# Will this change to a Trainium2 kernel pass its check?

The kernel runs 3 model parts in a row (llama1b, internvit, internlm) on the 8 cores of one Trainium2 chip. It is written with Tile and Bass and kept as a source tree under src/, which a build step joins into one file. The check builds it, runs it in the instruction-level simulator with the race detector on, and compares the outputs with a reference. The source before the change passes.

## The change

~~~diff
--- a/src/common/lanes.py
+++ b/src/common/lanes.py
@@ -5,6 +5,8 @@
         ins.then_inc(self.sem, 1)
         self.count += 1
         return self.sem, self.count
+    def settle(self):
+        self.wait((self.sem, self.count))
     def wait(self, *marks):
         for m in marks:
             if m is not None and self.seen.get(m[0].num, 0) < m[1]:
--- a/src/internlm/mlp.py
+++ b/src/internlm/mlp.py
@@ -26,6 +26,7 @@
     bu.free = e.at["hid3", half] = dve.mark(nc.vector.tensor_tensor(out=a.hid3T[:, 4 * half : 4 * half + 4, :], in0=bu.f[:, 0:384].rearrange("p (j n) -> p j n", j=4), in1=a.silu3[:, half].rearrange("p (j n) -> p j n", j=4), op=OP.mult))
 def clear(e):
     e.pool.wait(e.at["down"])
+    e.pool.settle()
     e.at["part4"] = e.pool.mark(e.nc.gpsimd.memset(e.arena.part4[96:128, :], 0.0))
     e.pool.wait(e.at["part4"])
 def down(e, side):
--- a/src/internvit/front.py
+++ b/src/internvit/front.py
@@ -20,6 +20,7 @@
 def ones(e):
     nc, a, pool = e.nc, e.arena, e.pool
     pool.wait(e.at["hTB free"])
+    pool.settle()
     for t, lo, value in ((a.q2T, 64, 0.0), (a.k2T, 64, 0.0)):
         pool.wait(pool.mark(nc.gpsimd.memset(t[lo:128], value)))
     pool.wait(pool.mark(nc.gpsimd.memset(a.k2T[64:65], 1.0)))
--- a/src/llama/front.py
+++ b/src/llama/front.py
@@ -50,19 +50,20 @@
     e.at["qk", t] = act.mark(nc.scalar.activation(out=a.qk[:, t % 2], in_=b.f[:, 0:320], func=AF.Copy, scale=rs))
     b.free = e.at["v", t] = act.mark(nc.scalar.activation(out=a.v[:, t, 0:64], in_=b.f[:, 320:384], func=AF.Copy, scale=rs))
 def rotary(e, t):
-    nc, a, pe, dve, pool = e.nc, e.arena, e.pe, e.dve, e.pool
-    qk, ra, rb, out = a.qk[:, t % 2], a.rot_a, a.rot_b, a.turned[:, t % 2]
+    nc, a, dve, pool = e.nc, e.arena, e.dve, e.pool
+    qk, ra, rb = a.qk[:, t % 2], a.rot_a, a.rot_b
     cos, sin = (a.trig[:, i, t, :] for i in range(2))
     pool.wait(e.at["qk", t], e.at["trig", t], e.at.get(("turned", t - 1)))
     nc.gpsimd.tensor_tensor(out=rb[:, :, 0:32], in0=qk[:, :, 32:64], in1=sin.unsqueeze(1).broadcast_to([128, 5, 32]), op=OP.mult)
-    crossed = pool.mark(nc.gpsimd.tensor_tensor(out=rb[:, :, 32:64], in0=qk[:, :, 0:32], in1=sin.unsqueeze(1).broadcast_to([128, 5, 32]), op=OP.mult))
+    e.at["crossed", t] = pool.mark(nc.gpsimd.tensor_tensor(out=rb[:, :, 32:64], in0=qk[:, :, 0:32], in1=sin.unsqueeze(1).broadcast_to([128, 5, 32]), op=OP.mult))
     dve.wait(e.at["qk", t], e.at["trig", t], e.at.get(("turned", t - 1)))
-    straight = dve.mark(nc.vector.tensor_tensor(out=ra[:].rearrange("p h (a n) -> p h a n", a=2), in0=qk.rearrange("p h (a n) -> p h a n", a=2), in1=cos.unsqueeze(1).unsqueeze(1).broadcast_to([128, 5, 2, 32]), op=OP.mult))
-    dve.wait(straight, crossed, e.at.get(("qkT", t - 2)))
+    e.at["straight", t] = dve.mark(nc.vector.tensor_tensor(out=ra[:].rearrange("p h (a n) -> p h a n", a=2), in0=qk.rearrange("p h (a n) -> p h a n", a=2), in1=cos.unsqueeze(1).unsqueeze(1).broadcast_to([128, 5, 2, 32]), op=OP.mult))
+def heads(e, t):
+    nc, a, pe, dve = e.nc, e.arena, e.pe, e.dve
+    ra, rb, out = a.rot_a, a.rot_b, a.turned[:, t % 2]
+    dve.wait(e.at["straight", t], e.at["crossed", t], e.at.get(("qkT", t - 2)))
     nc.vector.tensor_tensor(out=out[:, :, 0:32], in0=ra[:, :, 0:32], in1=rb[:, :, 0:32], op=OP.subtract)
     e.at["turned", t] = dve.mark(nc.vector.tensor_tensor(out=out[:, :, 32:64], in0=ra[:, :, 32:64], in1=rb[:, :, 32:64], op=OP.add))
-def heads(e, t):
-    nc, a, pe, dve = e.nc, e.arena, e.pe, e.dve
     b = e.banks.next(pe)
     pe.wait(e.at["turned", t])
     for h in range(5):
--- a/src/llama/middle.py
+++ b/src/llama/middle.py
@@ -7,6 +7,7 @@
     nc, a = e.nc, e.arena
     gate = e.gate("own", [a.own])
     e.pool.wait(e.at["pick"], e.at["fills"])
+    e.pool.settle()
     e.at["x1_zero"] = e.pool.mark(nc.gpsimd.memset(a.x1[32:64, :], 0.0))
     e.pool.wait(e.at["x1_zero"])
     e.sp.wait(e.at["fills"])
@@ -37,15 +38,18 @@
     act.wait(ready)
     act.wait(act.mark(nc.scalar.activation(out=out, in_=x, func=AF.Ln, scale=1.0 / 2048, bias=e.arena.eps[rw, :])))
     return act.mark(nc.scalar.activation(out=out, in_=out, func=AF.Exp, scale=-0.5))
-def spread(e, half):
-    nc, a, pe, act, dve = e.nc, e.arena, e.pe, e.act, e.dve
+def scale(e, half):
+    nc, a, act, dve = e.nc, e.arena, e.act, e.dve
     rw = slice(64 * half, 64 * half + 48)
     rs = a.small[rw, 45:46]
     before = e.at.get(("columns", half - 1))
     act.wait(e.at["rs1", half], before)
     dve.wait(e.at["rs1", half], before)
-    left = act.mark(nc.scalar.activation(out=a.xn[rw, 0:1024], in_=a.x1[rw, 0:1024], func=AF.Copy, scale=rs))
-    right = dve.mark(nc.vector.tensor_scalar(out=a.xn[rw, 1024:2048], in0=a.x1[rw, 1024:2048], scalar1=rs, scalar2=None, op0=OP.mult))
+    e.at["left1", half] = act.mark(nc.scalar.activation(out=a.xn[rw, 0:1024], in_=a.x1[rw, 0:1024], func=AF.Copy, scale=rs))
+    e.at["right1", half] = dve.mark(nc.vector.tensor_scalar(out=a.xn[rw, 1024:2048], in0=a.x1[rw, 1024:2048], scalar1=rs, scalar2=None, op0=OP.mult))
+def spread(e, half):
+    nc, a, dve = e.nc, e.arena, e.dve
+    rw = slice(64 * half, 64 * half + 48)
     g = gain(e, "llama1b_g_m")
     dve.wait(e.at["llama1b_g_m"])
     def evacuate(b, k0, turned):
@@ -53,8 +57,8 @@
         return dve.mark(nc.vector.tensor_tensor(
             out=a.hs[:, half, k0 : k0 + 8, :], in0=b.b[:].rearrange("p (k n) -> p k n", k=8)[:, :, 0:48],
             in1=g[:, k0 : k0 + 8].unsqueeze(2).broadcast_to([128, 8, 48]), op=OP.mult))
-    last = rows.columns(e, a.xn, rw, 16, [left, right], evacuate)
-    e.at["columns", half] = (pe.sem, pe.count)
+    last = rows.columns(e, a.xn, rw, 16, [e.at["left1", half], e.at["right1", half]], evacuate)
+    e.at["columns", half] = (e.pe.sem, e.pe.count)
     dst = a.hTB if half else a.hTA
     e.exchange.send(f"h{half}", dst[:], a.hs[:, half].rearrange("p k n -> p (k n)"), [dst, a.hs], [last], repeat="R p f -> S p R f")
 
--- a/src/llama/tail.py
+++ b/src/llama/tail.py
@@ -12,6 +12,7 @@
     e.exchange.send(f"l{half}", a.recvL[:, lo:hi, :], a.partL[:, lo:hi, :], [a.recvL, a.partL], [e.at["left", hi, q] for q in range(2)], rearrange="R (S i) t n -> S (R i) t n", i=16)
 def clear(e):
     e.pool.wait(e.at["columns", 1])
+    e.pool.settle()
     e.at["y0 clear"] = e.pool.mark(e.nc.gpsimd.memset(e.arena.y0[32:64, 0:1024], 0.0))
     e.pool.wait(e.at["y0 clear"])
 def sum_left(e, half):
--- a/src/schedule.py
+++ b/src/schedule.py
@@ -14,12 +14,14 @@
 from src.internvit import tail as iv_tail
 from src.llama import attention, front, middle, mlp, plan, tail
 STEPS = {"F": front.turn, "Q": front.project, "R": front.rotary, "H": front.heads, "S": attention.scores, "D": attention.maxima, "M": attention.max_rows,
-         "T": attention.weights, "V": attention.values, "X": attention.mix_columns, "W": attention.output}
-FIRST = "F0 Q0 R0 F1 Q1 R1 F2 H0 S0 D0 Q2 R2 H1 M0 S1 D1 T0 H2 S2 V0 X0 D2 M1 T1 W0 V1 X1 M2 T2 W1 V2 X2 F3 W2"
-SECOND = "F4 Q3 R3 F5 Q4 R4 A0 H3 Q5 R5 S3 D3 B0 H4 M3 T3 H5 S4 V3 X3 D4 W3 M4 T4 S5 V4 X4 D5 W4 M5 T5 V5 X5 W5"
+         "T": attention.weights, "V": attention.values, "X": attention.mix_columns, "W": attention.output,
+         "A": middle.residual, "E": middle.scale, "B": middle.spread}
+ATTEND1 = """
+    F0 Q0 F1 R0 F2 Q1 H0 F3 S0 R1 D0 Q2 H1 F4 R2 M0 S1 D1 Q3 H2 T0 M1 S2 V0 T1 Q4 R3 D2 H3 V1 M2 X0 S3 D3 T2 F5 V2 X1 R4 W0 X2 W1 W2 M3
+    Q5 H4 R5 T3 H5 S4 D4 A0 V3 M4 E0 S5 D5 T4 B0 X3 M5 V4 T5 W3 X4 V5 W4 X5 W5"""
 IV = {"S": iv_attention.scores, "D": iv_attention.maxima, "M": iv_attention.max_rows, "T": iv_attention.weights, "V": iv_attention.values, "X": iv_attention.mix_columns, "W": iv_attention.output,
       "R": tail.right, "N": iv_middle.norm, "P": iv_middle.spread}
-ATTEND = "S0 D0 S1 D1 M0 R4 T0 M1 S2 V0 X0 D2 T1 W0 S3 M2 V1 X1 D3 T2 W1 S4 M3 V2 X2 D4 T3 W2 N0 M4 V3 X3 T4 W3 P0 V4 X4 W4 R5 R6"
+ATTEND2 = "S0 D0 S1 D1 M0 R4 T0 M1 S2 V0 X0 D2 T1 W0 S3 M2 V1 X1 D3 T2 W1 S4 M3 V2 X2 D4 T3 W2 N0 M4 V3 X3 T4 W3 P0 V4 X4 W4 R5 R6"
 def run(tc, ins, outs):
     e = Env(tc, ins, outs)
     nc, a = tc.nc, e.arena
@@ -61,22 +63,16 @@
     front.trig(e, 1)
     consts.fill(e)
     front.trig(e, 2)
-    for step in FIRST.split():
+    for step in ATTEND1.split():
         STEPS[step[0]](e, int(step[1]))
+        if step in ("F0", "F1", "F2"):
+            front.trig(e, 3 + int(step[1]))
         if step == "F1":
             consts.load_biases(e)
             consts.load_gains(e, [n for n in consts.GAINS if n != "llama1b_g_a"], e.nc.sync)
-        if step in ("F0", "F1", "F2"):
-            front.trig(e, 3 + int(step[1]))
-    middle.own(e, pid)
-    consts.turn_biases(e)
-    for step in SECOND.split():
-        if step == "A0":
-            middle.residual(e, 0)
-        elif step == "B0":
-            middle.spread(e, 0)
-        else:
-            STEPS[step[0]](e, int(step[1]))
+        if step == "W0":
+            middle.own(e, pid)
+            consts.turn_biases(e)
     through = [(lane.sem, lane.count) for lane in (e.pe, e.act, e.dve, e.pool)]
     e.stream.join(12, *through)
     e.stream.join(13, *through)
@@ -85,6 +81,7 @@
         mlp.hidden(e, 0, j)
         if j == 2:
             middle.residual(e, 1)
+            middle.scale(e, 1)
         if j == 3:
             middle.spread(e, 1)
     for j in range(8):
@@ -121,7 +118,7 @@
     a = e.arena
     iv_front.project(e, 1)
     iv_front.value_rows(e)
-    for step in ATTEND.split():
+    for step in ATTEND2.split():
         IV[step[0]](e, int(step[1]))
         if step in ("R4", "R5", "R6"):
             i = int(step[1])
~~~

## Review

The diff reorders rotary, heads and the first attention schedule, and adds Lane.settle beside several memsets. This look opens src/llama/front.py around the rotary hunk: which tiles do rotary and heads write, which of them are single buffers, and what waits protect rot_a, rot_b, qk and turned before the change?

~~~text
$ cat -n src/llama/front.py | sed -n '1,80p'
1	from src.common.consts import gain
2	from src.common.norm import inv_sqrt
3	from src.common.names import AF, F32, OP
4	from src.llama.plan import view
5	def trig(e, t):
6	    a = e.arena
7	    gate = e.gate(f"trig{t}", [a.trig])
8	    for i, name in enumerate(("cos", "sin")):
9	        e.nc.scalar.dma_start(out=a.trig[:, i, t], in_=e.ins["llama1b_" + name][128 * t : 128 * t + 128, :]).then_inc(gate.sem, 16)
10	        e.at["trig", t] = gate.raise_by(16)
11	def turn(e, t):
12	    nc, a, pe, act, dve = e.nc, e.arena, e.pe, e.act, e.dve
13	    key = ("x", t)
14	    x = e.stream.tensor(key)[:, 0:2048]
15	    block, loaded = x.rearrange("p (f k) -> p k f", k=16), e.stream.mark[key]
16	    g = gain(e, "llama1b_g_a")
17	    for h in range(2):
18	        b = e.banks.next(pe)
19	        pe.wait(loaded, e.at["ident"])
20	        for k in range(8):
21	            ins = nc.tensor.transpose(out=b.b[:, 128 * k : 128 * k + 128], in_=block[:, 8 * h + k, :], identity=a.ident[:])
22	        turned = pe.mark(ins)
23	        dve.wait(turned, e.at["llama1b_g_a"], e.at.get(("qkv", t - 2)))
24	        b.free = e.at["xT", t, h] = dve.mark(nc.vector.tensor_tensor(
25	            out=a.xT[:, t % 2, 8 * h : 8 * h + 8, :], in0=b.b[:].rearrange("p (k n) -> p k n", n=128),
26	            in1=g[:, 8 * h : 8 * h + 8].unsqueeze(2).broadcast_to([128, 8, 128]), op=OP.mult))
27	    act.wait(loaded)
28	    ss, rs = a.small[:, t : t + 1], a.small[:, 8 + t : 9 + t]
29	    squared = act.mark(nc.scalar.activation(out=a.junk[:], in_=x, func=AF.Square, accum_out=ss))
30	    e.stream.release(key, turned, squared)
31	    e.at["rs", t] = inv_sqrt(e, rs, ss, 1.0 / 2048, squared)
32	def project(e, t):
33	    nc, a, pe, act = e.nc, e.arena, e.pe, e.act
34	    b = e.banks.next(pe)
35	    wq = view(e.stream.tensor("w_q"), [16, 256])
36	    wkv = view(e.stream.tensor("w_kv"), [2, 16, 64])
37	    pe.wait(e.stream.mark["w_q"])
38	    for k in range(16):
39	        pe.wait(e.at["xT", t, k // 8])
40	        nc.tensor.matmul(out=b.f[:, 0:256], lhsT=a.xT[:, t % 2, k, :], rhs=wq[:, k, :], start=k == 0, stop=k == 15)
41	    pe.wait(e.stream.mark["w_kv"])
42	    for k in range(16):
43	        ins = nc.tensor.matmul(out=b.f[:, 256:384], lhsT=a.xT[:, t % 2, k, :], rhs=wkv[:, :, k, :], start=k == 0, stop=k == 15)
44	    e.at["qkv", t] = pe.mark(ins)
45	    if t == 5:
46	        e.stream.release("w_q", e.at["qkv", t])
47	        e.stream.release("w_kv", e.at["qkv", t])
48	    act.wait(e.at["qkv", t], e.at["rs", t], e.at.get(("turned", t - 2)))
49	    rs = a.small[:, 8 + t : 9 + t]
50	    e.at["qk", t] = act.mark(nc.scalar.activation(out=a.qk[:, t % 2], in_=b.f[:, 0:320], func=AF.Copy, scale=rs))
51	    b.free = e.at["v", t] = act.mark(nc.scalar.activation(out=a.v[:, t, 0:64], in_=b.f[:, 320:384], func=AF.Copy, scale=rs))
52	def rotary(e, t):
53	    nc, a, pe, dve, pool = e.nc, e.arena, e.pe, e.dve, e.pool
54	    qk, ra, rb, out = a.qk[:, t % 2], a.rot_a, a.rot_b, a.turned[:, t % 2]
55	    cos, sin = (a.trig[:, i, t, :] for i in range(2))
56	    pool.wait(e.at["qk", t], e.at["trig", t], e.at.get(("turned", t - 1)))
57	    nc.gpsimd.tensor_tensor(out=rb[:, :, 0:32], in0=qk[:, :, 32:64], in1=sin.unsqueeze(1).broadcast_to([128, 5, 32]), op=OP.mult)
58	    crossed = pool.mark(nc.gpsimd.tensor_tensor(out=rb[:, :, 32:64], in0=qk[:, :, 0:32], in1=sin.unsqueeze(1).broadcast_to([128, 5, 32]), op=OP.mult))
59	    dve.wait(e.at["qk", t], e.at["trig", t], e.at.get(("turned", t - 1)))
60	    straight = dve.mark(nc.vector.tensor_tensor(out=ra[:].rearrange("p h (a n) -> p h a n", a=2), in0=qk.rearrange("p h (a n) -> p h a n", a=2), in1=cos.unsqueeze(1).unsqueeze(1).broadcast_to([128, 5, 2, 32]), op=OP.mult))
61	    dve.wait(straight, crossed, e.at.get(("qkT", t - 2)))
62	    nc.vector.tensor_tensor(out=out[:, :, 0:32], in0=ra[:, :, 0:32], in1=rb[:, :, 0:32], op=OP.subtract)
63	    e.at["turned", t] = dve.mark(nc.vector.tensor_tensor(out=out[:, :, 32:64], in0=ra[:, :, 32:64], in1=rb[:, :, 32:64], op=OP.add))
64	def heads(e, t):
65	    nc, a, pe, dve = e.nc, e.arena, e.pe, e.dve
66	    b = e.banks.next(pe)
67	    pe.wait(e.at["turned", t])
68	    for h in range(5):
69	        ins = nc.tensor.transpose(out=b.b[0:64, 128 * h : 128 * h + 128], in_=a.turned[:, t % 2, h, :], identity=a.ident[:])
70	    e.at["qkT", t] = pe.mark(ins)
71	    here = slice(128 * t, 128 * t + 128)
72	    dve.wait(e.at["qkT", t])
73	    nc.vector.tensor_copy(out=a.qT[0:64, :, here], in_=b.b[0:64, 0:512].rearrange("p (h n) -> p h n", h=4))
74	    b.free = e.at["heads", t] = dve.mark(nc.vector.tensor_copy(out=a.kT[0:64, here], in_=b.b[0:64, 512:640]))
~~~

It showed rot_a and rot_b as single buffers, guarded by the mark turned of t-1 (lines 56, 59), while xT, qk and turned alternate by t % 2; in the new order each H precedes the next R. The moved middle.own and the added settle remain. This look asks, from the middle.py hunk, what own waits for and writes, and which marks residual, scale and spread need.

~~~text
$ cat -n src/llama/middle.py | sed -n '1,66p'
1	from src.common import rows
2	from src.common.consts import gain
3	from src.common.names import AF, AXIS, OP
4	from src.common.norm import inv_sqrt
5	from concourse import bass
6	def own(e, pid):
7	    nc, a = e.nc, e.arena
8	    gate = e.gate("own", [a.own])
9	    e.pool.wait(e.at["pick"], e.at["fills"])
10	    e.at["x1_zero"] = e.pool.mark(nc.gpsimd.memset(a.x1[32:64, :], 0.0))
11	    e.pool.wait(e.at["x1_zero"])
12	    e.sp.wait(e.at["fills"])
13	    for t in range(6):
14	        r = rows.first_row(t)
15	        nc.sync.dma_start(out=a.own[r : r + 16, :], in_=e.ins["llama1b_x"][bass.ds(pid * 16 + 128 * t, 16), :]).then_inc(gate.sem, 16)
16	        e.at["own"] = gate.raise_by(16)
17	def residual(e, half):
18	    nc, a, pe, act, dve = e.nc, e.arena, e.pe, e.act, e.dve
19	    rw = slice(64 * half, 64 * half + 48)
20	    recv = a.recvB if half else a.recvA
21	    pe.wait(*(e.at[f"o{3 * half + s}", "got"] for s in range(3)), e.at["pick"])
22	    dve.wait(e.at["own"], e.at["pick"], e.at["x1_zero"])
23	    sq = a.small[rw, 40:44]
24	    for q in range(4):
25	        cols = slice(512 * q, 512 * q + 512)
26	        b = e.banks.next(pe)
27	        dve.wait(rows.gather(e, b, [(3 * half + s, recv[:, s, cols]) for s in range(3)]))
28	        b.free = dve.mark(nc.vector.tensor_tensor(out=a.x1[rw, cols], in0=b.f[rw, :], in1=a.own[rw, cols], op=OP.add))
29	        act.wait(b.free)
30	        squared = act.mark(nc.scalar.activation(out=a.junk[rw, cols], in_=a.x1[rw, cols], func=AF.Square, accum_out=sq[:, q : q + 1]))
31	    e.at["sum", half] = (pe.sem, pe.count)
32	    dve.wait(squared)
33	    total = dve.mark(nc.vector.tensor_reduce(out=a.small[rw, 44:45], in_=sq, axis=AXIS.X, op=OP.add))
34	    e.at["rs1", half] = inv_sqrt_rows(e, a.small[rw, 45:46], a.small[rw, 44:45], rw, total)
35	def inv_sqrt_rows(e, out, x, rw, ready):
36	    nc, act = e.nc, e.act
37	    act.wait(ready)
38	    act.wait(act.mark(nc.scalar.activation(out=out, in_=x, func=AF.Ln, scale=1.0 / 2048, bias=e.arena.eps[rw, :])))
39	    return act.mark(nc.scalar.activation(out=out, in_=out, func=AF.Exp, scale=-0.5))
40	def spread(e, half):
41	    nc, a, pe, act, dve = e.nc, e.arena, e.pe, e.act, e.dve
42	    rw = slice(64 * half, 64 * half + 48)
43	    rs = a.small[rw, 45:46]
44	    before = e.at.get(("columns", half - 1))
45	    act.wait(e.at["rs1", half], before)
46	    dve.wait(e.at["rs1", half], before)
47	    left = act.mark(nc.scalar.activation(out=a.xn[rw, 0:1024], in_=a.x1[rw, 0:1024], func=AF.Copy, scale=rs))
48	    right = dve.mark(nc.vector.tensor_scalar(out=a.xn[rw, 1024:2048], in0=a.x1[rw, 1024:2048], scalar1=rs, scalar2=None, op0=OP.mult))
49	    g = gain(e, "llama1b_g_m")
50	    dve.wait(e.at["llama1b_g_m"])
51	    def evacuate(b, k0, turned):
52	        dve.wait(turned)
53	        return dve.mark(nc.vector.tensor_tensor(
54	            out=a.hs[:, half, k0 : k0 + 8, :], in0=b.b[:].rearrange("p (k n) -> p k n", k=8)[:, :, 0:48],
55	            in1=g[:, k0 : k0 + 8].unsqueeze(2).broadcast_to([128, 8, 48]), op=OP.mult))
56	    last = rows.columns(e, a.xn, rw, 16, [left, right], evacuate)
57	    e.at["columns", half] = (pe.sem, pe.count)
58	    dst = a.hTB if half else a.hTA
59	    e.exchange.send(f"h{half}", dst[:], a.hs[:, half].rearrange("p k n -> p (k n)"), [dst, a.hs], [last], repeat="R p f -> S p R f")
~~~

It showed that own clears x1 rows 32:64 after pool has waited for pick and fills, and loads a.own after sp has waited for fills (lines 9-15), and that scale would write xn after rs1. own now follows W0, ahead of F-free steps such as Q5 and H4. This look asks where the tiles named in the diff are placed.

~~~text
$ grep -rnE '\b(x1|own|xn|rot_a|rot_b|xT|turned|junk|part4|q2T|y0|recvA|hs|hTA)\b.*=.*(tile|place|alloc|sbuf|at\(|tensor\(|over|view)|class Arena|def (place|tile|gather|columns|fill|gate)\b|"(x1|own|xn)"' src
src/llama/tail.py:25:        b.free = e.at["y0", half, q] = dve.mark(nc.vector.tensor_tensor(out=a.y0[rw, cols], in0=b.f[rw, :], in1=a.x1[rw, cols], op=OP.add))
src/llama/front.py:24:        b.free = e.at["xT", t, h] = dve.mark(nc.vector.tensor_tensor(
src/llama/front.py:63:    e.at["turned", t] = dve.mark(nc.vector.tensor_tensor(out=out[:, :, 32:64], in0=ra[:, :, 32:64], in1=rb[:, :, 32:64], op=OP.add))
src/llama/middle.py:8:    gate = e.gate("own", [a.own])
src/llama/middle.py:16:        e.at["own"] = gate.raise_by(16)
src/llama/middle.py:22:    dve.wait(e.at["own"], e.at["pick"], e.at["x1_zero"])
src/internvit/norms.py:32:            e.at["turned"] = dve.mark(nc.vector.tensor_tensor(out=out, in0=out, in1=wide(b), op=OP.add))
src/schedule.py:27:    y0, y1, y2 = (nc.dram_tensor(n, s, BF) for n, s in (("y0_all", [8, 112, 2048]), ("y1_all", [8, 112, 1024]), ("y2_all", [8, 16, 2048])))
src/common/arena.py:16:    "x1": (TOP + 2592, [128, 2048], F32),
src/common/arena.py:17:    "own": (TOP + 10784, [128, 2048], BF),
src/common/arena.py:19:    "xn": (TOP + 14880, [128, 2048], BF),
src/common/arena.py:80:class Arena:
src/common/rows.py:4:def gather(e, bank, pieces, base=()):
src/common/rows.py:14:def columns(e, src, rows, blocks, ready, evacuate):
src/common/consts.py:38:def fill(e):
src/common/env.py:18:    def gate(self, name, tensors):
src/common/exchange.py:44:        e.at[name, "own"] = own.raise_by(16)
src/build.py:181:    def place(name):
~~~

It located the placement in src/common/arena.py: x1 at TOP + 2592, own at TOP + 10784, xn at TOP + 14880. This look reads that table: which tiles share bytes with x1, own and xn, and so might still be read by the later Q5 or H5 steps after own has run?

~~~text
$ cat -n src/common/arena.py | sed -n '1,80p'
1	from math import prod
2	from src.common.names import BF, F32
3	SLOT, SLOTS = 8192, 12
4	TOP = SLOT * SLOTS
5	PLAN = {
6	    "ident": (TOP, [128, 128], BF),
7	    "mask": (TOP + 256, [128, 128], BF),
8	    "pick": (TOP + 512, [128, 208], BF),
9	    "cols": (TOP + 928, [128, 8], F32),
10	    "gains": (TOP + 960, [128, 80], BF),
11	    "z": (TOP + 1312, [128, 2, 4, 65], BF),
12	    "small": (TOP + 2368, [128, 48], F32),
13	    "eps": (TOP + 2560, [128, 1], F32),
14	    "small2": (TOP + 112832, [128, 64], F32),
15	    "ones": (TOP + 113088, [128, 112], BF),
16	    "x1": (TOP + 2592, [128, 2048], F32),
17	    "own": (TOP + 10784, [128, 2048], BF),
18	    "y0": (TOP + 10784, [128, 2048], BF),
19	    "xn": (TOP + 14880, [128, 2048], BF),
20	    "junk": (TOP + 14880, [128, 2048], BF),
21	    "xn2": (TOP + 14880, [128, 1024], BF),
22	    "brow": (TOP + 16928, [33, 1024], BF),
23	    "hs": (TOP + 18976, [128, 2, 16, 48], BF),
24	    "vecrows": (TOP + 18976, [128, 128], BF),
25	    "hs2a": (TOP + 18976, [128, 8, 32], BF),
26	    "hs2b": (TOP + 19488, [128, 8, 48], BF),
27	    "hs3a": (TOP + 20256, [128, 8, 16], BF),
28	    "hs3b": (TOP + 20512, [128, 8, 64], BF),
29	    "hs4": (TOP + 21536, [128, 16, 16], BF),
30	    "hTA": (TOP + 22048, [128, 8, 768], BF),
31	    "silu": (TOP + 34336, [128, 2, 384], F32),
32	    "pT": (TOP + 37408, [128, 2, 6, 4, 128], BF),
33	    "part": (TOP + 49696, [128, 3, 2048], BF),
34	    "recvA": (TOP + 61984, [128, 3, 2048], BF),
35	    "recvB": (TOP + 74272, [128, 3, 2048], BF),
36	    "xT": (TOP + 86560, [128, 2, 16, 128], BF),
37	    "qT": (TOP + 94752, [128, 4, 768], BF),
38	    "kT": (TOP + 100896, [128, 768], BF),
39	    "v": (TOP + 102432, [128, 6, 65], BF),
40	    "qk": (TOP + 103232, [128, 2, 5, 64], F32),
41	    "rot_a": (TOP + 105792, [128, 5, 64], F32),
42	    "rot_b": (TOP + 107072, [128, 5, 64], F32),
43	    "turned": (TOP + 108352, [128, 2, 5, 64], BF),
44	    "trig": (TOP + 109632, [128, 3, 6, 32], BF),
45	    "mix": (TOP + 110784, [128, 2, 4, 64], BF),
46	    "mixT": (TOP + 111808, [128, 2, 2, 128], BF),
47	    "hTB": (TOP + 37408, [128, 8, 768], BF),
48	    "hid": (TOP + 49696, [128, 8, 768], BF),
49	    "partL": (TOP + 61984, [128, 5, 1024], BF),
50	    "recvL": (TOP + 72224, [128, 5, 1024], BF),
51	    "recvR": (TOP + 22048, [128, 7, 1024], BF),
52	    "flat": (TOP + 91680, [128, 1024], BF),
53	    "h2Ta": (TOP + 36384, [128, 8, 256], BF),
54	    "h2Tb": (TOP + 40480, [128, 8, 384], BF),
55	    "v2": (TOP + 46624, [128, 5, 2, 65], BF),
56	    "v2T": (TOP + 47936, [128, 640], BF),
57	    "mix2": (TOP + 47936, [128, 2, 128], BF),
58	    "mix2T": (TOP + 48448, [128, 2, 128], BF),
59	    "q2T": (TOP + 82464, [128, 2, 640], BF),
60	    "k2T": (TOP + 85024, [128, 2, 640], BF),
61	    "p2T": (TOP + 66080, [128, 2, 10, 128], BF),
62	    "part2": (TOP + 36384, [128, 5, 1024], BF),
63	    "recv2": (TOP + 72224, [128, 5, 1024], BF),
64	    "x1b": (TOP + 87584, [128, 1024], F32),
65	    "h3Ta": (TOP + 93728, [128, 8, 128], BF),
66	    "h3Tb": (TOP + 36384, [128, 8, 512], BF),
67	    "hid2": (TOP + 82464, [128, 4, 640], BF),
68	    "recvM": (TOP + 46624, [128, 1, 1024], BF),
69	    "partM": (TOP + 61984, [128, 5, 1024], BF),
70	    "y1": (TOP + 91680, [128, 1024], BF),
71	    "h4T": (TOP + 49696, [128, 8, 256], BF),
72	    "recv4": (TOP + 53792, [128, 2, 1024], BF),
73	    "part4": (TOP + 57888, [128, 2048], BF),
74	    "hid3T": (TOP + 22048, [128, 8, 96], BF),
75	    "silu3": (TOP + 23584, [128, 2, 384], F32),
76	    "y2": (TOP + 2592, [128, 2048], BF),
77	}
78	LATE = (TOP + 96448, TOP + 104640)
79	END = max(at + (4 if dt is F32 else 2) * prod(shape[1:]) for at, shape, dt in PLAN.values())
80	class Arena:
~~~

This look follows settle and mark in the lanes.py hunk: how do mark, wait and seen work, and what does a wait on the lane's own count order?

~~~text
$ cat -n src/common/lanes.py | sed -n '1,50p'
1	class Lane:
2	    def __init__(self, tc, eng, name):
3	        self.eng, self.name, self.sem, self.count, self.seen = eng, name, tc.alloc_semaphore(name), 0, {}
4	    def mark(self, ins):
5	        ins.then_inc(self.sem, 1)
6	        self.count += 1
7	        return self.sem, self.count
8	    def wait(self, *marks):
9	        for m in marks:
10	            if m is not None and self.seen.get(m[0].num, 0) < m[1]:
11	                self.eng.wait_ge(*m)
12	                self.seen[m[0].num] = m[1]
13	class Gate:
14	    def __init__(self, tc, name, tensors):
15	        self.sem, self.count, self.tensors = tc.alloc_semaphore(name), 0, tensors
16	    def raise_by(self, n):
17	        self.count += n
18	        return self.sem, self.count
~~~

In arena.py own and x1 share bytes with y0 and y2, while xn shares bytes with junk and brow, and hs with vecrows. In lanes.py settle waits for the lane's last mark, skipped if already seen. This look asks who takes PSUM banks, who touches xn, junk, brow or vecrows, and where the pool lane marks or waits.

~~~text
$ grep -rnE 'banks|\.(junk|xn|brow|vecrows|own|x1)\b|\bsettle|pool\.(mark|wait)|pool\b.*=' src
src/llama/tail.py:14:    e.pool.wait(e.at["columns", 1])
src/llama/tail.py:15:    e.at["y0 clear"] = e.pool.mark(e.nc.gpsimd.memset(e.arena.y0[32:64, 0:1024], 0.0))
src/llama/tail.py:16:    e.pool.wait(e.at["y0 clear"])
src/llama/tail.py:23:        b = e.banks.next(e.pe)
src/llama/tail.py:25:        b.free = e.at["y0", half, q] = dve.mark(nc.vector.tensor_tensor(out=a.y0[rw, cols], in0=b.f[rw, :], in1=a.x1[rw, cols], op=OP.add))
src/llama/tail.py:41:    b = e.banks.next(e.pe)
src/llama/tail.py:47:    b.free = e.at["y0_all"] = dve.mark(nc.vector.tensor_tensor(out=a.y0[0:n, out], in0=b.f[0:n, :], in1=a.x1[0:n, out], op=OP.add))
src/llama/mlp.py:6:    at, banks = (j % 2) * 128, []
src/llama/mlp.py:10:        b = e.banks.next(pe)
src/llama/mlp.py:15:        banks.append((b, m))
src/llama/mlp.py:18:    (bg, mg), (bu, mu) = banks
src/llama/mlp.py:30:    b = e.banks.next(pe)
src/llama/front.py:18:        b = e.banks.next(pe)
src/llama/front.py:29:    squared = act.mark(nc.scalar.activation(out=a.junk[:], in_=x, func=AF.Square, accum_out=ss))
src/llama/front.py:34:    b = e.banks.next(pe)
src/llama/front.py:53:    nc, a, pe, dve, pool = e.nc, e.arena, e.pe, e.dve, e.pool
src/llama/front.py:56:    pool.wait(e.at["qk", t], e.at["trig", t], e.at.get(("turned", t - 1)))
src/llama/front.py:58:    crossed = pool.mark(nc.gpsimd.tensor_tensor(out=rb[:, :, 32:64], in0=qk[:, :, 0:32], in1=sin.unsqueeze(1).broadcast_to([128, 5, 32]), op=OP.mult))
src/llama/front.py:66:    b = e.banks.next(pe)
src/llama/attention.py:14:        b, w = e.banks.next(pe), hi - lo
src/llama/attention.py:38:    b = e.banks.next(pe)
src/llama/attention.py:51:        b = e.banks.next(pe)
src/llama/attention.py:59:    b = e.banks.next(pe)
src/llama/attention.py:72:    b = e.banks.next(pe)
src/llama/attention.py:85:        b = e.banks.next(pe)
src/llama/middle.py:8:    gate = e.gate("own", [a.own])
src/llama/middle.py:9:    e.pool.wait(e.at["pick"], e.at["fills"])
src/llama/middle.py:10:    e.at["x1_zero"] = e.pool.mark(nc.gpsimd.memset(a.x1[32:64, :], 0.0))
src/llama/middle.py:11:    e.pool.wait(e.at["x1_zero"])
src/llama/middle.py:15:        nc.sync.dma_start(out=a.own[r : r + 16, :], in_=e.ins["llama1b_x"][bass.ds(pid * 16 + 128 * t, 16), :]).then_inc(gate.sem, 16)
src/llama/middle.py:26:        b = e.banks.next(pe)
src/llama/middle.py:28:        b.free = dve.mark(nc.vector.tensor_tensor(out=a.x1[rw, cols], in0=b.f[rw, :], in1=a.own[rw, cols], op=OP.add))
src/llama/middle.py:30:        squared = act.mark(nc.scalar.activation(out=a.junk[rw, cols], in_=a.x1[rw, cols], func=AF.Square, accum_out=sq[:, q : q + 1]))
src/llama/middle.py:47:    left = act.mark(nc.scalar.activation(out=a.xn[rw, 0:1024], in_=a.x1[rw, 0:1024], func=AF.Copy, scale=rs))
src/llama/middle.py:48:    right = dve.mark(nc.vector.tensor_scalar(out=a.xn[rw, 1024:2048], in0=a.x1[rw, 1024:2048], scalar1=rs, scalar2=None, op0=OP.mult))
src/llama/middle.py:56:    last = rows.columns(e, a.xn, rw, 16, [left, right], evacuate)
src/internvit/tail.py:10:        b = e.banks.next(pe)
src/internvit/tail.py:11:        base = [(a.ones[32:33, 0:n], a.brow[32:33, cols])]
src/internvit/mlp.py:12:            b = e.banks.next(pe)
src/internvit/mlp.py:33:        b = e.banks.next(pe)
(105 lines in all)
~~~

The lines shown name callers of banks.next, but not the bank count. This look follows the STEPS table of the schedule hunk into the attention steps: which banks, tiles and marks pass between S, D, M, T, V, X and W, and which are indexed by t % 2?

~~~text
$ cat -n src/llama/attention.py | sed -n '1,80p'
1	from src.common.names import AF, AXIS, OP
2	def scores(e, t):
3	    nc, a, pe = e.nc, e.arena, e.pe
4	    here, n = slice(128 * t, 128 * t + 128), 128 * (t + 1)
5	    pe.wait(e.at["heads", t], e.at["mask"])
6	    main = min(n, 512)
7	    per = 512 // main
8	    groups = [(list(range(h, h + per)), 0, main) for h in range(0, 4, per)]
9	    if n > 512:
10	        tail = n - 512
11	        groups += [(list(range(h, h + 512 // tail)), 512, n) for h in range(0, 4, 512 // tail)]
12	    e.at["scores", t] = []
13	    for hs, lo, hi in groups:
14	        b, w = e.banks.next(pe), hi - lo
15	        for i, h in enumerate(hs):
16	            o = b.f[:, i * w : (i + 1) * w]
17	            last = hi == n
18	            ins = nc.tensor.matmul(out=o, lhsT=a.qT[:, h, here], rhs=a.kT[:, lo:hi], start=True, stop=not last)
19	            if last:
20	                ins = nc.tensor.matmul(out=o[:, w - 128 : w], lhsT=a.ident[:], rhs=a.mask[:], start=False, stop=True)
21	        e.at["scores", t].append((b, pe.mark(ins), hs, lo, w))
22	def maxima(e, t):
23	    nc, a, dve = e.nc, e.arena, e.dve
24	    z, top = a.z[:, t % 2, :, 64], a.small[:, 24 + 8 * (t % 2) : 32 + 8 * (t % 2)]
25	    wide = t > 3
26	    dve.wait(e.at.get(("maxT", t - 2)))
27	    for b, m, hs, lo, w in e.at["scores", t]:
28	        dve.wait(m)
29	        at = (4 if lo else 0) + hs[0]
30	        dst = top[:, at : at + len(hs)] if wide else z[:, hs[0] : hs[-1] + 1]
31	        b.free = dve.mark(nc.vector.tensor_reduce(out=dst, in_=b.f[:, 0 : len(hs) * w].rearrange("p (h n) -> p h n", n=w), axis=AXIS.X, op=OP.max, negate=True))
32	    if wide:
33	        dve.wait(b.free)
34	        dve.mark(nc.vector.tensor_tensor(out=z, in0=top[:, 0:4], in1=top[:, 4:8], op=OP.min))
35	    e.at["max", t] = (dve.sem, dve.count)
36	def max_rows(e, t):
37	    nc, a, pe, act = e.nc, e.arena, e.pe, e.act
38	    b = e.banks.next(pe)
39	    pe.wait(e.at["max", t])
40	    for h in range(4):
41	        ins = nc.tensor.transpose(out=b.b[0:65, 128 * h : 128 * h + 128], in_=a.z[:, t % 2, h, :], identity=a.ident[:])
42	    e.at["maxT", t] = pe.mark(ins)
43	    act.wait(e.at["maxT", t], e.at["max", t])
44	    b.free = e.at["row", t] = act.mark(nc.scalar.copy(out=a.qT[64:65, :, 128 * t : 128 * t + 128], in_=b.b[64:65, 0:512].rearrange("p (h n) -> p h n", h=4)))
45	def weights(e, t):
46	    nc, a, pe, act = e.nc, e.arena, e.pe, e.act
47	    here = slice(128 * t, 128 * t + 128)
48	    pe.wait(e.at["row", t])
49	    act.wait(e.at.get(("values", t - 2)))
50	    for r in range(t + 1):
51	        b = e.banks.next(pe)
52	        ins = nc.tensor.matmul(out=b.f[:], lhsT=a.kT[:, 128 * r : 128 * r + 128], rhs=a.qT[:, :, here], start=True, stop=r < t)
53	        if r == t:
54	            ins = nc.tensor.matmul(out=b.f[:], lhsT=a.mask[:], rhs=a.ident[:].unsqueeze(1).broadcast_to([128, 4, 128]), start=False, stop=True)
55	        act.wait(pe.mark(ins))
56	        b.free = e.at["exp", t, r] = act.mark(nc.scalar.activation(out=a.pT[:, t % 2, r], in_=b.f[:].rearrange("p (h n) -> p h n", h=4), func=AF.Exp, scale=0.125))
57	def values(e, t):
58	    nc, a, pe, dve = e.nc, e.arena, e.pe, e.dve
59	    b = e.banks.next(pe)
60	    pe.wait(e.at["exp", t, t])
61	    for h in range(4):
62	        for r in range(t + 1):
63	            ins = nc.tensor.matmul(out=b.f[:, 65 * h : 65 * h + 65], lhsT=a.pT[:, t % 2, r, h, :], rhs=a.v[:, r, :], start=r == 0, stop=r == t)
64	    e.at["values", t] = pe.mark(ins)
65	    o = b.f[:, 0:260].rearrange("p (h n) -> p h n", h=4)
66	    inv = a.small[:, 16 + 4 * (t % 2) : 20 + 4 * (t % 2)].unsqueeze(2)
67	    dve.wait(e.at["values", t], e.at.get(("mix", t - 2)))
68	    dve.wait(dve.mark(nc.vector.reciprocal(out=inv, in_=o[:, :, 64:65])), e.at.get(("mixT", t - 2)))
69	    b.free = e.at["mix", t] = dve.mark(nc.vector.tensor_tensor(out=a.mix[:, t % 2], in0=o[:, :, 0:64], in1=inv.broadcast_to([128, 4, 64]), op=OP.mult))
70	def mix_columns(e, t):
71	    nc, a, pe, dve = e.nc, e.arena, e.pe, e.dve
72	    b = e.banks.next(pe)
73	    pe.wait(e.at["mix", t])
74	    for j in range(2):
75	        ins = nc.tensor.transpose(out=b.b[:, 128 * j : 128 * j + 128], in_=a.mix[:, t % 2, 2 * j : 2 * j + 2, :], identity=a.ident[:])
76	    e.at["mixT", t] = pe.mark(ins)
77	    dve.wait(e.at["mixT", t], e.at.get(("part", t - 2, "pe")))
78	    b.free = e.at["mixed", t] = dve.mark(nc.vector.tensor_copy(out=a.mixT[:, t % 2], in_=b.b[:, 0:256].rearrange("p (j n) -> p j n", j=2)))
79	def output(e, t):
80	    nc, a, pe = e.nc, e.arena, e.pe
~~~

The list of callers of banks.next was cut at 40 of 105 lines. In attention.py the longest new bank lifetime is S2 to D2: four banks, then V0 one, T1 two and Q4 one, eight in total. This look asks how many banks exist, how next and release work, and which file holds the stream.

~~~text
$ grep -rnE 'class |def |\.free|range\(|SLOT|queue|self\.(sem|order|lanes|at)\b|wait\(' src/common
src/common/norm.py:2:def inv_sqrt(e, out, x, scale, ready):
src/common/norm.py:5:    act.wait(ready, e.at["fills"])
src/common/norm.py:6:    act.wait(act.mark(nc.scalar.activation(out=out, in_=x, func=AF.Ln, scale=scale, bias=e.arena.eps[0:rows, :])))
src/common/arena.py:3:SLOT, SLOTS = 8192, 12
src/common/arena.py:4:TOP = SLOT * SLOTS
src/common/arena.py:80:class Arena:
src/common/arena.py:81:    def __init__(self, nc):
src/common/arena.py:84:        self.slots = [place(f"slot{i}", at, [128, SLOT // 2], BF) for i, at in enumerate([*range(0, TOP, SLOT), *LATE])]
src/common/arena.py:86:    def __getattr__(self, name):
src/common/sections.py:4:def section(e, name):
src/common/sections.py:17:                lane.wait((lane.sem, lane.count))
src/common/banks.py:2:class Bank:
src/common/banks.py:3:    def __init__(self, ap):
src/common/banks.py:4:        self.f, self.b, self.free = ap, ap.bitcast(BF), None
src/common/banks.py:5:class Banks:
src/common/banks.py:6:    def __init__(self, nc):
src/common/banks.py:8:        self.ring, self.n = [Bank(self.tensor[:, i, :]) for i in range(8)], 0
src/common/banks.py:9:    def next(self, lane):
src/common/banks.py:11:        assert b.free != "held", f"bank {self.n % 8} is taken again before its reader is known"
src/common/banks.py:13:        lane.wait(b.free)
src/common/banks.py:14:        b.free = "held"
src/common/stream.py:1:class Stream:
src/common/stream.py:2:    def __init__(self, e, tensors, now):
src/common/stream.py:4:        self.queue, self.free, self.slot_of, self.mark, self.n = [], [(s, ()) for s in range(now)], {}, {}, 0
src/common/stream.py:6:    def want(self, *loads):
src/common/stream.py:7:        self.queue += loads
src/common/stream.py:9:    def feed(self):
src/common/stream.py:11:        while self.queue and self.free:
src/common/stream.py:12:            key, parts = self.queue.pop(0)
src/common/stream.py:13:            s, marks = self.free.pop(0)
src/common/stream.py:15:            e.sp.wait(*marks)
src/common/stream.py:22:    def tensor(self, key):
src/common/stream.py:25:    def release(self, key, *marks):
src/common/stream.py:26:        self.free.append((self.slot_of[key], marks))
src/common/stream.py:28:    def join(self, slot, *marks):
src/common/stream.py:29:        self.free.append((slot, marks))
src/common/names.py:8:ALL = [list(range(CORES))]
src/common/lanes.py:1:class Lane:
src/common/lanes.py:2:    def __init__(self, tc, eng, name):
src/common/lanes.py:3:        self.eng, self.name, self.sem, self.count, self.seen = eng, name, tc.alloc_semaphore(name), 0, {}
(99 lines in all)
~~~

banks.py has 8 banks in a ring and asserts against reuse of a held one (lines 8-14); S2 to D2 uses eight, with H3 after D2. feed puts its waits on e.sp, which own also uses. This look reads run in schedule.py: which loads are queued, in what order, and what stands around the moved own and turn_biases?

~~~text
$ cat -n src/schedule.py | sed -n '25,100p'
25	    nc, a = tc.nc, e.arena
26	    pid = nc.sync.partition_id()
27	    y0, y1, y2 = (nc.dram_tensor(n, s, BF) for n, s in (("y0_all", [8, 112, 2048]), ("y1_all", [8, 112, 1024]), ("y2_all", [8, 16, 2048])))
28	    with section(e, "llama"):
29	        llama_attention(e, pid)
30	        llama_mlp(e)
31	    with section(e, "internvit"):
32	        internvit_attention(e)
33	        internvit_middle(e, y0)
34	    with section(e, "internvit_mlp"):
35	        iv_mlp.up(e, 1)
36	        e.nc.scalar.preload_act_table_set("silu_and_others")
37	        for u in range(1, 5):
38	            iv_mlp.down(e, u)
39	            if u % 2 == 0:
40	                iv_mlp.send(e, u - 1, u + 1)
41	    store(e, pid, 0, y0)
42	    with section(e, "internlm_up"):
43	        lm_mlp.up(e, 0)
44	        iv_tail.run(e, 1)
45	        iv_tail.run(e, 2)
46	        e.exchange.to_rank0("y1", y1, a.y1[0:112, :], [y1, a.y1], [e.at["y1", i] for i in range(3)])
47	    store(e, pid, 1, y1)
48	    with section(e, "internlm_down"):
49	        lm_mlp.up(e, 1)
50	        lm_mlp.down(e, 0)
51	        lm_mlp.down(e, 1)
52	        lm_mlp.rows_out(e, 0)
53	        lm_mlp.rows_out(e, 1)
54	        e.exchange.to_rank0("y2", y2, a.y2[16:32, :], [y2, a.y2], [e.at["y2", side, q] for side in range(2) for q in range(2)])
55	    nc.sync.dma_start(out=outs[2][:, :].rearrange("(c i) n -> c i n", i=16), in_=y2[0:6], cond=pid < 1)
56	def llama_attention(e, pid):
57	    e.stream.want(*plan.loads(e.ins), *iv_plan.loads(e.ins), *lm_plan.loads(e.ins))
58	    consts.load_gains(e, ["llama1b_g_a"], e.nc.scalar)
59	    front.trig(e, 0)
60	    e.nc.scalar.preload_act_table_set("natural_log_exp_and_others")
61	    front.trig(e, 1)
62	    consts.fill(e)
63	    front.trig(e, 2)
64	    for step in FIRST.split():
65	        STEPS[step[0]](e, int(step[1]))
66	        if step == "F1":
67	            consts.load_biases(e)
68	            consts.load_gains(e, [n for n in consts.GAINS if n != "llama1b_g_a"], e.nc.sync)
69	        if step in ("F0", "F1", "F2"):
70	            front.trig(e, 3 + int(step[1]))
71	    middle.own(e, pid)
72	    consts.turn_biases(e)
73	    for step in SECOND.split():
74	        if step == "A0":
75	            middle.residual(e, 0)
76	        elif step == "B0":
77	            middle.spread(e, 0)
78	        else:
79	            STEPS[step[0]](e, int(step[1]))
80	    through = [(lane.sem, lane.count) for lane in (e.pe, e.act, e.dve, e.pool)]
81	    e.stream.join(12, *through)
82	    e.stream.join(13, *through)
83	def llama_mlp(e):
84	    for j in range(8):
85	        mlp.hidden(e, 0, j)
86	        if j == 2:
87	            middle.residual(e, 1)
88	        if j == 3:
89	            middle.spread(e, 1)
90	    for j in range(8):
91	        mlp.hidden(e, 1, j)
92	        if j == 0:
93	            tail.clear(e)
94	            iv_plan.fold(e, 0, [e.at["columns", 1]])
95	        if j == 4:
96	            iv_plan.fold(e, 1, [e.at["fold", 0]])
97	    e.at["hTB free"] = (e.pe.sem, e.pe.count)
98	    e.nc.scalar.preload_act_table_set("natural_log_exp_and_others")
99	    tail.left(e, 1)
100	    tail.left(e, 2)
~~~

schedule.py orders the stream loads as llama, internvit, internlm, and puts load_biases after F1 and own after FIRST; the exact llama load order is in plan, not printed. This look takes own's waits on pick and fills, and turn_biases, to consts.py: who raises these marks, and which tiles do fill, load_biases and turn_biases touch?

~~~text
$ cat -n src/common/consts.py | sed -n '1,80p'
1	from src.common.names import AXIS, F32, OP
2	MASKED = -float(2**30)
3	GAINS = {
4	    "llama1b_g_a": (0, 16), "llama1b_g_m": (16, 16), "internvit_g_a": (32, 8), "internvit_b_a": (40, 8),
5	    "internvit_g_m": (48, 8), "internvit_b_m": (56, 8), "internlm_g_m": (64, 16),
6	}
7	BIASES = {"internvit_b_up": (0, 4), "internvit_b_q": (4, 1), "internvit_b_k": (5, 1), "internvit_b_v": (6, 1)}
8	def gain(e, name):
9	    at, n = GAINS[name]
10	    return e.arena.gains[:, at : at + n]
11	def bias(e, name, rows=slice(0, 128)):
12	    at, n = BIASES[name]
13	    return e.arena.cols[rows, at : at + n]
14	def load_gains(e, names, queue):
15	    for name in names:
16	        at, n = GAINS[name]
17	        out, src = e.arena.gains[:, at : at + n], e.ins[name][:]
18	        if name == "internlm_g_m":
19	            out, src = out.rearrange("p (a k) -> p a k", a=2), src.rearrange("(a p k) -> p a k", a=2, k=8)
20	        else:
21	            src = src.rearrange("(p k) -> p k", k=n)
22	        gate = e.gate(name, [e.arena.gains])
23	        queue.dma_start(out=out, in_=src).then_inc(gate.sem, 16)
24	        e.at[name] = gate.raise_by(16)
25	def load_biases(e):
26	    rows = e.arena.vecrows
27	    e.act.wait(e.at["fills"])
28	    gate = e.gate("biases", [rows])
29	    for name, (at, n) in BIASES.items():
30	        e.nc.scalar.dma_start(out=rows[at : at + n, :], in_=e.ins[name][:].rearrange("(k p) -> k p", p=128)).then_inc(gate.sem, 16)
31	        e.at["bias_rows"] = gate.raise_by(16)
32	def turn_biases(e):
33	    a, b = e.arena, e.banks.next(e.pe)
34	    e.pe.wait(e.at["bias_rows"])
35	    m = e.pe.mark(e.nc.tensor.transpose(out=b.b[:, 0:128], in_=a.vecrows[:], identity=a.ident[:]))
36	    e.dve.wait(m)
37	    b.free = e.at["biases"] = e.dve.mark(e.nc.vector.tensor_copy(out=a.cols[:, 0:8], in_=b.b[:, 0:8]))
38	def fill(e):
39	    nc, a, pool, dve = e.nc, e.arena, e.pool, e.dve
40	    one, low, dig = a.x1[:, 0:128], a.x1[:, 128:256], a.x1[:, 256:384].rearrange("p (i b) -> p i b", b=8)
41	    nc.gpsimd.memset(one, 1.0)
42	    pool.wait(pool.mark(nc.gpsimd.memset(low, 0.0)))
43	    nc.gpsimd.affine_select(out=dig, in_=one.rearrange("p (i b) -> p i b", b=8), pattern=[[-1, 16], [-16, 8]], compare_op=OP.is_equal, fill=0.0, base=0, channel_multiplier=1)
44	    pool.wait(pool.mark(nc.gpsimd.affine_select(out=one, in_=one, pattern=[[-1, 128]], compare_op=OP.is_equal, fill=0.0, base=0, channel_multiplier=1)))
45	    e.at["ident"] = pool.mark(nc.gpsimd.tensor_copy(out=a.ident[:], in_=one))
46	    pool.wait(pool.mark(nc.gpsimd.affine_select(out=low, in_=low, pattern=[[-1, 128]], compare_op=OP.is_ge, fill=MASKED, base=0, channel_multiplier=1)))
47	    e.at["mask"] = pool.mark(nc.gpsimd.tensor_copy(out=a.mask[:], in_=low))
48	    nc.gpsimd.memset(a.z[:], 0.0)
49	    nc.gpsimd.memset(a.v[:, :, 64:65], 1.0)
50	    pool.wait(pool.mark(nc.gpsimd.memset(a.eps[:], 1e-6)))
51	    pool.mark(nc.gpsimd.memset(a.qT[64:128], 0.0))
52	    pool.wait(pool.mark(nc.gpsimd.memset(a.kT[64:128], 0.0)))
53	    pool.wait(pool.mark(nc.gpsimd.memset(a.kT[64:65, :], 1.0)))
54	    nc.gpsimd.memset(a.own[:], 0.0)
55	    nc.gpsimd.memset(a.ones[:], 1.0)
56	    nc.gpsimd.memset(a.vecrows[:], 0.0)
57	    e.at["fills"] = pool.mark(nc.gpsimd.memset(a.pick[:], 0.0))
58	    dve.wait(e.at["fills"])
59	    ones = a.x1[:, 384:400]
60	    dve.wait(dve.mark(nc.vector.tensor_reduce(out=ones, in_=dig, axis=AXIS.X, op=OP.add)))
61	    e.at["pick"] = dve.mark(nc.vector.tensor_copy(out=a.pick[:, 96:112], in_=ones))
~~~

fill uses x1 as scratch on pool (lines 40-47); the last x1 reader is on dve before the mark pick (59-61), which own awaits, and own's memset precedes fills. turn_biases waits for bias_rows, takes a bank and reads vecrows and ident. This look opens the exchange behind the W and B sends: which queues and marks does it use?

~~~text
$ cat -n src/common/exchange.py | sed -n '1,70p'
1	from concourse.replica_groups import get_cc_xor_peer_info
2	from src.common.names import ALL
3	ARRIVALS = 3 * 16 + 4 * 8
4	class Exchange:
5	    def __init__(self, e):
6	        self.e, self.first = e, True
7	    def send(self, name, out, src, tensors, after, repeat=None, rearrange=None, **sizes):
8	        e = self.e
9	        got, sent = e.gate("got_" + name, tensors[:1]), e.gate("sent_" + name, tensors[1:])
10	        e.pool.wait(*after)
11	        extra = dict(bir_kernel_barrier=ALL) if self.first else {}
12	        self.first = False
13	        kind = dict(repeat=repeat) if repeat else dict(rearrange=rearrange)
14	        e.nc.gpsimd.remote_dma_broadcast_einops(out, src, remote_sem=got.sem, local_sem=sent.sem, sizes=sizes or None, **kind, **extra)
15	        e.at[name, "got"] = got.raise_by(16)
16	        e.at[name, "sent"] = sent.raise_by(e.nc.gpsimd.remote_dma_broadcast_local_sem_inc)
17	    def credit(self, name, buffers, after):
18	        e = self.e
19	        gate, sent = e.gate("credit_" + name, []), e.gate("said_" + name, [])
20	        e.pool.wait(*after)
21	        word = e.nc.gpsimd.remote_sem_update_broadcast(gate.sem, sent.sem, replica_group_size=8, release=buffers)
22	        e.at[name] = gate.raise_by(word.ins.remote_sem_inc())
23	        e.at[name, "sent"] = sent.raise_by(word.ins.local_sem_inc())
24	    def to_rank0(self, name, out, src, tensors, after):
25	        e, g = self.e, self.e.nc.gpsimd
26	        got, sent = e.gate("got_" + name, tensors[:1]), e.gate("sent_" + name, tensors[1:])
27	        e.pool.wait(*after)
28	        for arm in g.switch_core_id(n=512):
29	            rank = arm.logical % 8
30	            if rank:
31	                to = get_cc_xor_peer_info(arm.logical, rank, node_id_4=arm.node_id_4)
32	                engines = bin(to.peer_dma_mask).count("1")
33	                assert engines == (16 if rank < 4 else 8)
34	                g.remote_dma(out[rank], src, got.sem, sent.sem, pid=to.peer_pid, routing_id=to.peer_routing_id, dma_engine_mask=to.peer_dma_mask)
35	                g.sem_inc(got.sem, ARRIVALS)
36	                if engines < 16:
37	                    g.sem_inc(sent.sem, 16 - engines)
38	            else:
39	                g.sem_inc(sent.sem, 16)
40	        e.at[name, "got"], e.at[name, "sent"] = got.raise_by(ARRIVALS), sent.raise_by(16)
41	        own = e.gate("own_" + name, tensors)
42	        e.act.wait(*after)
43	        e.nc.scalar.dma_start(out=out[0], in_=src).then_inc(own.sem, 16)
44	        e.at[name, "own"] = own.raise_by(16)
~~~

This look finishes the consumer side, the output step in attention.py that the new order puts as W0 X2 W1 W2 and later W3: which banks, part slots, marks and stream releases does it use?

~~~text
$ cat -n src/llama/attention.py | sed -n '79,110p'
79	def output(e, t):
80	    nc, a, pe = e.nc, e.arena, e.pe
81	    wo = e.stream.tensor("w_o")[:].rearrange("p (j n) -> p j n", j=2)
82	    part = a.part[:, t % 3, :]
83	    pe.wait(e.at["mixed", t], e.stream.mark["w_o"])
84	    for q in range(4):
85	        b = e.banks.next(pe)
86	        for j in range(2):
87	            ins = nc.tensor.matmul(out=b.f[:], lhsT=a.mixT[:, t % 2, j, :], rhs=wo[:, j, 512 * q : 512 * q + 512], start=j == 0, stop=j == 1)
88	        m = e.at["part", t, "pe"] = pe.mark(ins)
89	        lane, copy = ((e.act, nc.scalar.copy), (e.dve, nc.vector.tensor_copy))[q == 1]
90	        lane.wait(m, e.at.get((f"o{t - 3}", "sent")))
91	        b.free = e.at["part", t, q] = lane.mark(copy(out=part[:, 512 * q : 512 * q + 512], in_=b.f[:]))
92	    if t == 5:
93	        e.stream.release("w_o", m)
94	    dst = a.recvB if t > 2 else a.recvA
95	    after = [e.at["part", t, q] for q in range(4)]
96	    e.exchange.send(f"o{t}", dst[:, t % 3, :], part, [dst, a.part], after, rearrange="R (S i) n -> S (R i) n", i=16)
~~~

The output step keeps its own waits: part slot t % 3 awaits the sent mark of t-3, mixT is guarded by the part mark, and W order is unchanged. exchange.send waits on pool for marks already emitted. What stays open includes the body of gate, rows.columns and rows.gather, and the stream plan. The question for the check is whether any of these hides an order the change breaks.

## Verdict

1. The change moves the last part of rotary into heads, splits scale out of spread, merges the two llama step lists, moves own and turn_biases after W0, and adds settle.
2. rot_a and rot_b are single. rotary waits for turned of t-1 (front.py 56, 59); each H(t-1) precedes R(t) in ATTEND1, so those marks exist. xT, qk and turned (23, 48, 61) also find their t-2 marks.
3. Marks fetched with get in attention.py 26, 49, 67, 68, 77, 90 exist: M0 precedes D2, V0 precedes T2, X0 precedes V2, W0 precedes X2, and the later steps follow likewise.
4. The heaviest risk is banks: S2 holds four, V0 takes one, T1 two, Q4 one. That is the whole ring of 8 (banks.py 8), and D2 frees before H3 takes the next. The held assertion should not fire.
5. own: x1 scratch is read last before pick (consts.py 59-61), own is cleared before fills, and both are awaited (middle.py 9, 12). x1 and own share no bytes with attention tiles (arena.py 16-18).
6. xn shares bytes with junk; F5 precedes E0 and rs1 follows the squares. vecrows is read before B0 writes hs.
7. settle waits for earlier marks of its own lane (lanes.py 4-12).
8. F5, Q5, W5 keep the order of slot releases. The bodies of gate, rows.py and stream plan were not read; that risk is open and judged small.

Forecast: passes.

## The check

~~~text
tile_stack_llama1b_internvit_internlm.py: 30 modules, 1285 lines
Relative error of output 0 in the simulator: 4.035e-03
Relative error of output 1 in the simulator: 5.367e-03
Relative error of output 2 in the simulator: 6.607e-03
1 passed
~~~

## What the pass rests on

The check passed, with relative errors from 4.035e-03 to 6.607e-03. The tightest place found in ATTEND1 is S2 to D2, where all 8 banks of the ring are held or taken. This look asks of banks.py whether next counts before or after its assertion, and so which bank index a ninth request would name.

~~~text
$ cat -n src/common/banks.py | sed -n '1,20p'
1	from src.common.names import BF, F32
2	class Bank:
3	    def __init__(self, ap):
4	        self.f, self.b, self.free = ap, ap.bitcast(BF), None
5	class Banks:
6	    def __init__(self, nc):
7	        self.tensor = nc.alloc_psum_tensor("banks", [128, 8, 512], F32)
8	        self.ring, self.n = [Bank(self.tensor[:, i, :]) for i in range(8)], 0
9	    def next(self, lane):
10	        b = self.ring[self.n % 8]
11	        assert b.free != "held", f"bank {self.n % 8} is taken again before its reader is known"
12	        self.n += 1
13	        lane.wait(b.free)
14	        b.free = "held"
15	        return b
~~~

This look prints the step lists of the changed schedule.py: on which line do D2 and H3 stand as whole text, so that the order of these two can be exchanged alone?

~~~text
$ grep -rnE 'F0 Q0|Q5 H4|ATTEND' src/schedule.py
19:ATTEND1 = """
20:    F0 Q0 F1 R0 F2 Q1 H0 F3 S0 R1 D0 Q2 H1 F4 R2 M0 S1 D1 Q3 H2 T0 M1 S2 V0 T1 Q4 R3 D2 H3 V1 M2 X0 S3 D3 T2 F5 V2 X1 R4 W0 X2 W1 W2 M3
21:    Q5 H4 R5 T3 H5 S4 D4 A0 V3 M4 E0 S5 D5 T4 B0 X3 M5 V4 T5 W3 X4 V5 W4 X5 W5"""
24:ATTEND2 = "S0 D0 S1 D1 M0 R4 T0 M1 S2 V0 X0 D2 T1 W0 S3 M2 V1 X1 D3 T2 W1 S4 M3 V2 X2 D4 T3 W2 N0 M4 V3 X3 T4 W3 P0 V4 X4 W4 R5 R6"
66:    for step in ATTEND1.split():
121:    for step in ATTEND2.split():
~~~

banks.py counts after its assertion (lines 10-12), so the message names the bank asked for. ATTEND1 holds D2 and H3 side by side on line 20. The question here is whether the maxima of tile 2 must be emitted before heads of tile 3 for the ring of 8 banks to suffice.

D2 before H3 gives the four banks of S2 a known reader before the ring comes round. S2 holds 4 banks, V0 takes 1, T1 takes 2 and Q4 takes 1: 8 in total. With H3 ahead of D2, heads asks for a ninth while the first bank of S2 is still marked held, so banks.py line 11 should raise at the build. From F0 to M1, 23 banks are taken, so the ninth request is number 31 counted from zero, bank 7.

~~~diff
--- a/src/schedule.py
+++ b/src/schedule.py
@@ -17,7 +17,7 @@
          "T": attention.weights, "V": attention.values, "X": attention.mix_columns, "W": attention.output,
          "A": middle.residual, "E": middle.scale, "B": middle.spread}
 ATTEND1 = """
-    F0 Q0 F1 R0 F2 Q1 H0 F3 S0 R1 D0 Q2 H1 F4 R2 M0 S1 D1 Q3 H2 T0 M1 S2 V0 T1 Q4 R3 D2 H3 V1 M2 X0 S3 D3 T2 F5 V2 X1 R4 W0 X2 W1 W2 M3
+    F0 Q0 F1 R0 F2 Q1 H0 F3 S0 R1 D0 Q2 H1 F4 R2 M0 S1 D1 Q3 H2 T0 M1 S2 V0 T1 Q4 R3 H3 D2 V1 M2 X0 S3 D3 T2 F5 V2 X1 R4 W0 X2 W1 W2 M3
     Q5 H4 R5 T3 H5 S4 D4 A0 V3 M4 E0 S5 D5 T4 B0 X3 M5 V4 T5 W3 X4 V5 W4 X5 W5"""
 IV = {"S": iv_attention.scores, "D": iv_attention.maxima, "M": iv_attention.max_rows, "T": iv_attention.weights, "V": iv_attention.values, "X": iv_attention.mix_columns, "W": iv_attention.output,
       "R": tail.right, "N": iv_middle.norm, "P": iv_middle.spread}
~~~

Likely refused at the build: AssertionError from src/common/banks.py line 11, reached from front.heads for H3, with the text that bank 7 is taken again before its reader is known. No core should run.

~~~text
tile_stack_llama1b_internvit_internlm.py: 30 modules, 1285 lines
src/main.py:6: in tile_stack_llama1b_internvit_internlm_kernel
src/schedule.py:31: in schedule__run
src/schedule.py:67: in schedule__llama_attention
src/llama/front.py:67: in llama_front__heads
src/common/banks.py:11: in next
E   AssertionError: bank 7 is taken again before its reader is known
1 failed
~~~

## Why

In src/common/banks.py, next hands out 8 PSUM banks in turn and asserts that the bank it reaches is not still "held". In ATTEND1, S2 takes four banks, which stay held until D2 sets their free marks; V0 takes one, T1 two and Q4 one, and D2 stands before H3 asks for the next. The changed kernel passed in that order; with H3 ahead of D2 the build stopped in heads with "bank 7 is taken again before its reader is known". That isolates this one order. The runs do not isolate the reuse of rot_a and rot_b in src/llama/front.py, the moved own, or settle.

In the old and the changed step lists no bank was still held when the ring came back to it, and the one order tried that broke this was refused.

Read before the verdict: src/llama/front.py:1-80, src/llama/middle.py:1-66, src/common/arena.py:1-80, src/common/lanes.py:1-50, src/llama/attention.py:1-80, src/schedule.py:25-100, src/common/consts.py:1-80, src/common/exchange.py:1-70, src/llama/attention.py:79-110.
